# Will this change to a Trainium2 kernel pass its check?

The kernel runs 3 model parts in a row (llama1b, internvit, internlm) on the 8 cores of one Trainium2 chip. It is written with Tile and Bass and kept as a source tree under src/, which a build step joins into one file. The check builds it, runs it in the instruction-level simulator with the race detector on, and compares the outputs with a reference. The source before the change passes.

## The change

~~~diff
--- a/src/common/banks.py
+++ b/src/common/banks.py
@@ -13,4 +13,9 @@
         lane.wait(*(b.free if isinstance(b.free, list) else [b.free]))
         b.free = "held"
         return b
+    def row(self, n):
+        if self.n % 8 + n > 8:
+            self.n += -self.n % 8
+        at = self.n % 8
+        return self.tensor[:, at : at + n, :].rearrange("p b n -> p (b n)")
 
--- a/src/common/config.py
+++ b/src/common/config.py
@@ -13,6 +13,6 @@
     mix: str
     mixT: str
     small: str
-    top: int
+    reads: int
     inv: int
 
--- a/src/common/softmax.py
+++ b/src/common/softmax.py
@@ -1,42 +1,38 @@
 from src.common.names import AF, AXIS, OP
-def groups(c, t):
-    n = 128 * (t + 1 if c.causal else c.tiles)
-    main, out = min(n, 512), []
-    for lo, hi in ((0, main), (main, n)):
-        if hi > lo:
-            per = min(512 // (hi - lo), c.heads)
-            out += [(list(range(h, h + per)), lo, hi) for h in range(0, c.heads, per)]
-    return out, n
 def scores(e, c, t, ready):
     nc, a, pe = e.nc, e.arena, e.pe
     q, k = getattr(a, c.q), getattr(a, c.k)
-    e.at[c.tag + "scores", t] = []
+    n = 128 * (t + 1 if c.causal else c.tiles)
+    flat, banks, marks = e.banks.row(-(-c.heads * n // 512)), [], []
     pe.wait(*ready)
-    banks, n = groups(c, t)
-    for hs, lo, hi in banks:
-        b, w = e.banks.next(pe), hi - lo
-        masked = c.causal and hi == n
-        for i, h in enumerate(hs):
-            o = b.f[:, i * w : (i + 1) * w]
-            ins = nc.tensor.matmul(out=o, lhsT=q[:, h, 128 * t : 128 * t + 128], rhs=k[:, h % k.shape[1], lo:hi], start=True, stop=not masked)
+    for h in range(c.heads):
+        at, end = h * n, h * n + n
+        while at < end:
+            if at % 512 == 0:
+                banks.append(e.banks.next(pe))
+            w = min(end - at, 512 - at % 512)
+            o, masked = banks[-1].f[:, at % 512 : at % 512 + w], c.causal and at + w == end
+            ins = nc.tensor.matmul(out=o, lhsT=q[:, h, 128 * t : 128 * t + 128], rhs=k[:, h % k.shape[1], at - h * n : at - h * n + w], start=True, stop=not masked)
             if masked:
                 ins = nc.tensor.matmul(out=o[:, w - 128 : w], lhsT=a.ident[:], rhs=a.mask[:], start=False, stop=True)
-        e.at[c.tag + "scores", t].append((b, pe.mark(ins), hs, lo, w))
+            at += w
+            if at % 512 == 0 or at == c.heads * n:
+                marks.append(pe.mark(ins))
+    per = min(c.heads, max(1, c.reads // n))
+    e.at[c.tag + "scores", t] = []
+    for h in range(0, c.heads, per):
+        lo, hi = h * n, (h + per) * n
+        used = slice(lo // 512, (hi - 1) // 512 + 1)
+        e.at[c.tag + "scores", t].append((flat[:, lo:hi].rearrange("p (h n) -> p h n", n=n), slice(h, h + per), banks[used], marks[used][-1]))
 def maxima(e, c, t, free=()):
     nc, a, dve = e.nc, e.arena, e.dve
-    z, top = a.z[:, t % 2, 0 : c.heads, 64], getattr(a, c.small)[:, c.top + 2 * c.heads * (t % 2) :]
-    todo = e.at[c.tag + "scores", t]
-    split = todo[-1][3] > 0
+    z = a.z[:, t % 2, 0 : c.heads, 64]
     dve.wait(e.at.get((c.tag + "maxT", t - 2)), e.at.get((c.tag + "max", t - 2)), *free)
-    for b, m, hs, lo, w in todo:
+    for src, hs, banks, m in e.at[c.tag + "scores", t]:
         dve.wait(m)
-        at = (c.heads if lo else 0) + hs[0]
-        dst = top[:, at : at + len(hs)] if split else z[:, hs[0] : hs[-1] + 1]
-        b.free = dve.mark(nc.vector.tensor_reduce(out=dst, in_=b.f[:, 0 : len(hs) * w].rearrange("p (h n) -> p h n", n=w), axis=AXIS.X, op=OP.max, negate=True))
-    if split:
-        dve.wait(b.free)
-        dve.mark(nc.vector.tensor_tensor(out=z, in0=top[:, 0 : c.heads], in1=top[:, c.heads : 2 * c.heads], op=OP.min))
-    e.at[c.tag + "max", t] = dve.last()
+        e.at[c.tag + "max", t] = dve.mark(nc.vector.tensor_reduce(out=z[:, hs], in_=src, axis=AXIS.X, op=OP.max, negate=True))
+        for b in banks:
+            b.free = dve.last()
 def max_rows(e, c, t):
     nc, a, pe, act = e.nc, e.arena, e.pe, e.act
     b = e.banks.next(pe)
--- a/src/internvit/config.py
+++ b/src/internvit/config.py
@@ -1,6 +1,6 @@
 from src.common.config import Attention
 TILES, WIDTH = 5, 1024
-ATTENTION = Attention("2", 2, TILES, False, "ad", q="q2T", k="k2T", v="v2", p="p2T", mix="mix2", mixT="mix2T", small="small2", top=16, inv=24)
+ATTENTION = Attention("2", 2, TILES, False, "ad", q="q2T", k="k2T", v="v2", p="p2T", mix="mix2", mixT="mix2T", small="small2", reads=640, inv=24)
 HALVES = ((0, 2), (2, 5))
 HALF_ROWS = (slice(0, 48), slice(64, 112))
 
--- a/src/llama/config.py
+++ b/src/llama/config.py
@@ -1,4 +1,4 @@
 from src.common.config import Attention
 TILES, WIDTH = 6, 2048
-ATTENTION = Attention("1", 4, TILES, True, "adaa", q="qT", k="kT", v="v", p="pT", mix="mix", mixT="mixT", small="small", top=24, inv=16)
+ATTENTION = Attention("1", 4, TILES, True, "adaa", q="qT", k="kT", v="v", p="pT", mix="mix", mixT="mixT", small="small", reads=1024, inv=16)
 
~~~

## Review

The diff adds Banks.row, which may advance the bank counter, and lets one score row span several banks. This look, from the first hunk, asks how next picks a bank, what it waits for, and how b.free is kept.

~~~text
$ cat -n src/common/banks.py | sed -n '1,40p'
1	from src.common.names import BF, F32
2	class Bank:
3	    def __init__(self, ap):
4	        self.f, self.b, self.free = ap, ap.bitcast(BF), None
5	class Banks:
6	    def __init__(self, nc):
7	        self.tensor = nc.alloc_psum_tensor("banks", [128, 8, 512], F32)
8	        self.ring, self.n = [Bank(self.tensor[:, i, :]) for i in range(8)], 0
9	    def next(self, lane):
10	        b = self.ring[self.n % 8]
11	        assert b.free != "held", f"bank {self.n % 8} is taken again before its reader is known"
12	        self.n += 1
13	        lane.wait(*(b.free if isinstance(b.free, list) else [b.free]))
14	        b.free = "held"
15	        return b
~~~

Lines 9-15 show that next takes ring[n % 8], asserts that it is not held, and waits for its free marks. This grep asks where banks are taken and where they are freed across src.

~~~text
$ grep -rnE 'banks|\.free\b|scores\(|maxima\(|max_rows\(' src
src/llama/tail.py:30:    banks, cols = [e.banks.next(e.pe) for _ in range(2)], [slice(512 * q, 512 * q + 512) for q in range(2)]
src/llama/tail.py:32:    marks = rows.gather(e, *((b, q, pieces(q)) for q, b in enumerate(banks)))
src/llama/tail.py:33:    for q, b in enumerate(banks):
src/llama/tail.py:35:        b.free = e.at["y0", half, q] = dve.mark(nc.vector.tensor_tensor(out=a.y0[rw, cols[q]], in0=b.f[rows.home(rw, q), :], in1=a.x1[rw, cols[q]], op=OP.add))
src/llama/tail.py:54:    banks = [e.banks.next(e.pe) for _ in range(2)]
src/llama/tail.py:55:    marks = rows.gather(e, *((b, q, [piece(t, q) for t in ((0,), (0, 1, 2), (3, 4, 5))[i]]) for q, b in enumerate(banks)))
src/llama/tail.py:57:    for q, b in enumerate(banks):
src/llama/tail.py:60:        b.free = e.at["y0 right", i] = dve.mark(nc.vector.tensor_tensor(out=a.y0[rw, out], in0=b.f[rows.home(rw, q), :], in1=a.x1[rw, out], op=OP.add))
src/llama/front.py:22:        b = e.banks.next(pe)
src/llama/front.py:27:        b.free, e.at["xT", t, h] = scaled(e, out, b.b[:].rearrange("p (k n) -> p k n", n=128), g[:, ks])
src/llama/front.py:35:    b, wq = e.banks.next(pe), view(e.stream.tensor("w_q"), [16, 256])
src/llama/front.py:53:    b.free = e.at["v", t] = act.mark(nc.scalar.activation(out=a.v[:, t, 0, 0:64], in_=b.f[:, 320:384], func=AF.Copy, scale=rs))
src/llama/attention.py:5:def scores(e, t):
src/llama/attention.py:6:    softmax.scores(e, C, t, [e.at["heads", t], e.at["mask"], e.at["pads"]])
src/llama/attention.py:7:def maxima(e, t):
src/llama/attention.py:8:    softmax.maxima(e, C, t)
src/llama/attention.py:9:def max_rows(e, t):
src/llama/attention.py:10:    softmax.max_rows(e, C, t)
src/llama/middle.py:28:        banks = [e.banks.next(e.pe) for _ in range(2)]
src/llama/middle.py:30:        marks = rows.gather(e, *((b, i, pieces(q0 + i)) for i, b in enumerate(banks)))
src/llama/middle.py:31:        for i, b in enumerate(banks):
src/llama/middle.py:34:            b.free = dve.mark(nc.vector.tensor_tensor(out=a.x1[rw, cols[q]], in0=b.f[rows.home(rw, i), :], in1=a.own[rw, cols[q]], op=OP.add))
src/llama/middle.py:35:            act.wait(b.free)
src/llama/hidden.py:5:    w, b = view(e.stream.tensor(key), [16, 256]), e.banks.next(e.pe)
src/llama/rotary.py:26:    b, out = e.banks.next(pe), a.turned[:, t % 2]
src/llama/rotary.py:33:    b.free = e.at["heads", t] = dve.mark(nc.vector.tensor_copy(out=a.qkT[0:64, 2:5, here], in_=heads_of(b.b[64:128, 0:384])))
src/internvit/tail.py:7:    banks, cols = [e.banks.next(pe) for _ in range(2)], [slice(512 * q, 512 * q + 512) for q in range(2)]
src/internvit/tail.py:10:    marks = rows.gather(e, *((b, q, todo(q), (a.bias49, a.y0[:, cols[q]])) for q, b in enumerate(banks)))
src/internvit/tail.py:12:    for q, b in enumerate(banks):
src/internvit/tail.py:14:        b.free = e.at["y1", i] = e.at["y1", i, q] = dve.mark(nc.vector.tensor_tensor(out=a.y1[rw, cols[q]], in0=b.f[rows.home(rw, q), :], in1=a.x1b[rw, cols[q]], op=OP.add))
src/internvit/project.py:13:    banks, ks = [e.banks.next(e.pe) for _ in groups], range(8)
src/internvit/project.py:17:        for b, (i,) in zip(banks, groups):
src/internvit/project.py:21:    for b, parts in zip(banks, groups):
src/internvit/project.py:24:        b.free = []
src/internvit/project.py:27:            b.free += evacuate(e, src, i, u0, u1 - u0, done)
src/internvit/project.py:49:    a, b = e.arena, e.banks.next(e.pe)
src/internvit/project.py:53:    b.free = e.at["v2"] = e.dve.mark(e.dve.copy(a.v2[:, :, :, 0:64], b.b[:, 0:640].rearrange("p (u h n) -> p u h n", u=5, h=2)))
src/internvit/up.py:19:        b = e.banks.next(e.pe)
src/internvit/up.py:23:            b.free = gelu(e, b.f[:, 128 * j : 128 * j + 128], j, 0, m)
src/internvit/up.py:28:        e.at["up banks"] = [e.banks.next(e.pe) for _ in range(4)]
(109 lines in all)
~~~

The first hunk's file showed one eight-bank ring whose banks are freed by marks. This look at the file of the third hunk asks what scores, maxima and their followers take and release.

~~~text
$ cat -n src/common/softmax.py | sed -n '1,80p'
1	from src.common.names import AF, AXIS, OP
2	def groups(c, t):
3	    n = 128 * (t + 1 if c.causal else c.tiles)
4	    main, out = min(n, 512), []
5	    for lo, hi in ((0, main), (main, n)):
6	        if hi > lo:
7	            per = min(512 // (hi - lo), c.heads)
8	            out += [(list(range(h, h + per)), lo, hi) for h in range(0, c.heads, per)]
9	    return out, n
10	def scores(e, c, t, ready):
11	    nc, a, pe = e.nc, e.arena, e.pe
12	    q, k = getattr(a, c.q), getattr(a, c.k)
13	    e.at[c.tag + "scores", t] = []
14	    pe.wait(*ready)
15	    banks, n = groups(c, t)
16	    for hs, lo, hi in banks:
17	        b, w = e.banks.next(pe), hi - lo
18	        masked = c.causal and hi == n
19	        for i, h in enumerate(hs):
20	            o = b.f[:, i * w : (i + 1) * w]
21	            ins = nc.tensor.matmul(out=o, lhsT=q[:, h, 128 * t : 128 * t + 128], rhs=k[:, h % k.shape[1], lo:hi], start=True, stop=not masked)
22	            if masked:
23	                ins = nc.tensor.matmul(out=o[:, w - 128 : w], lhsT=a.ident[:], rhs=a.mask[:], start=False, stop=True)
24	        e.at[c.tag + "scores", t].append((b, pe.mark(ins), hs, lo, w))
25	def maxima(e, c, t, free=()):
26	    nc, a, dve = e.nc, e.arena, e.dve
27	    z, top = a.z[:, t % 2, 0 : c.heads, 64], getattr(a, c.small)[:, c.top + 2 * c.heads * (t % 2) :]
28	    todo = e.at[c.tag + "scores", t]
29	    split = todo[-1][3] > 0
30	    dve.wait(e.at.get((c.tag + "maxT", t - 2)), e.at.get((c.tag + "max", t - 2)), *free)
31	    for b, m, hs, lo, w in todo:
32	        dve.wait(m)
33	        at = (c.heads if lo else 0) + hs[0]
34	        dst = top[:, at : at + len(hs)] if split else z[:, hs[0] : hs[-1] + 1]
35	        b.free = dve.mark(nc.vector.tensor_reduce(out=dst, in_=b.f[:, 0 : len(hs) * w].rearrange("p (h n) -> p h n", n=w), axis=AXIS.X, op=OP.max, negate=True))
36	    if split:
37	        dve.wait(b.free)
38	        dve.mark(nc.vector.tensor_tensor(out=z, in0=top[:, 0 : c.heads], in1=top[:, c.heads : 2 * c.heads], op=OP.min))
39	    e.at[c.tag + "max", t] = dve.last()
40	def max_rows(e, c, t):
41	    nc, a, pe, act = e.nc, e.arena, e.pe, e.act
42	    b = e.banks.next(pe)
43	    pe.wait(e.at[c.tag + "max", t])
44	    for h in range(c.heads):
45	        ins = nc.tensor.transpose(out=b.b[0:65, 128 * h : 128 * h + 128], in_=a.z[:, t % 2, h, :], identity=a.ident[:])
46	    e.at[c.tag + "maxT", t] = pe.mark(ins)
47	    act.wait(e.at[c.tag + "maxT", t], e.at[c.tag + "max", t])
48	    row = getattr(a, c.q)[64:65, :, 128 * t : 128 * t + 128]
49	    b.free = e.at[c.tag + "row", t] = act.mark(nc.scalar.copy(out=row, in_=b.b[64:65, 0 : 128 * c.heads].rearrange("p (h n) -> p h n", h=c.heads)))
50	def weights(e, c, t, free=()):
51	    nc, a, pe, act = e.nc, e.arena, e.pe, e.act
52	    q, k, p = getattr(a, c.q), getattr(a, c.k), getattr(a, c.p)
53	    here, n, per = slice(128 * t, 128 * t + 128), t + 1 if c.causal else c.tiles, 4 // c.heads
54	    pe.wait(e.at[c.tag + "row", t])
55	    act.wait(e.at.get((c.tag + "values", t - 2)), *free)
56	    for r0 in range(0, n, per):
57	        b, rs = e.banks.next(pe), range(r0, min(r0 + per, n))
58	        for i, r in enumerate(rs):
59	            keys = slice(128 * r, 128 * r + 128)
60	            if k.shape[1] == 1:
61	                ins = nc.tensor.matmul(out=b.f[:], lhsT=k[:, 0, keys], rhs=q[:, :, here], start=True, stop=not c.causal or r < t)
62	                if c.causal and r == t:
63	                    ins = nc.tensor.matmul(out=b.f[:], lhsT=a.mask[:], rhs=a.ident[:].unsqueeze(1).broadcast_to([128, 4, 128]), start=False, stop=True)
64	            else:
65	                for h in range(c.heads):
66	                    at = 128 * (c.heads * i + h)
67	                    ins = nc.tensor.matmul(out=b.f[:, at : at + 128], lhsT=k[:, h, keys], rhs=q[:, h, here], start=True, stop=True)
68	        e.at[c.tag + "weights", t] = pe.mark(ins)
69	        act.wait(e.at[c.tag + "weights", t])
70	        src = b.f[:, 0 : 128 * c.heads * len(rs)].rearrange("p (r h n) -> p r h n", h=c.heads, n=128)
71	        b.free = e.at[c.tag + "exp", t] = act.mark(nc.scalar.activation(out=p[:, t % 2, rs.start : rs.stop], in_=src, func=AF.Exp, scale=0.125))
~~~

Those lines showed every score bank held from scores until its reduction in maxima, while the grep was cut at 40 of 109 lines, so its list of bank users is incomplete. Hazards: a skip reaching a held bank, waits in a cycle, a lost free mark, a changed reader of scores or top. This grep asks who calls the three steps and who else reads them.

~~~text
$ grep -rnE '(scores|maxima|max_rows|weights|values)\b|\.top\b|Attention\(|banks\.n\b|small2?\b' src
src/llama/config.py:3:ATTENTION = Attention("1", 4, TILES, True, "adaa", q="qT", k="kT", v="v", p="pT", mix="mix", mixT="mixT", small="small", top=24, inv=16)
src/llama/tail.py:43:        free = [e.at["2values", 4]] if i == 4 else [e.at["r0", "sent"]]
src/llama/front.py:9:    x, ss = e.stream.tensor(("x", t))[:, 0:WIDTH], a.small[:, t : t + 1]
src/llama/front.py:12:    e.at["rs", t] = inv_sqrt(e, a.small[:, 8 + t : 9 + t], ss, 1.0 / WIDTH, e.at["squared", t])
src/llama/front.py:32:    keys_values(e, t)
src/llama/front.py:40:def keys_values(e, t):
src/llama/front.py:51:    rs = a.small[:, 8 + t : 9 + t]
src/llama/attention.py:5:def scores(e, t):
src/llama/attention.py:6:    softmax.scores(e, C, t, [e.at["heads", t], e.at["mask"], e.at["pads"]])
src/llama/attention.py:7:def maxima(e, t):
src/llama/attention.py:8:    softmax.maxima(e, C, t)
src/llama/attention.py:9:def max_rows(e, t):
src/llama/attention.py:10:    softmax.max_rows(e, C, t)
src/llama/attention.py:11:def weights(e, t):
src/llama/attention.py:12:    softmax.weights(e, C, t)
src/llama/attention.py:13:def values(e, t):
src/llama/attention.py:14:    mix.values(e, C, t)
src/llama/middle.py:25:    sq = a.small[rw, 40:44]
src/llama/middle.py:38:    total = dve.mark(nc.vector.tensor_reduce(out=a.small[rw, 44:45], in_=sq, axis=AXIS.X, op=OP.add))
src/llama/middle.py:39:    e.at["rs1", half] = inv_sqrt(e, a.small[rw, 45:46], a.small[rw, 44:45], 1.0 / WIDTH, total, rw)
src/llama/middle.py:42:    e.at["normed1", half] = over_rms(e, e.arena.x1, e.arena.xn, e.arena.small[rw, 45:46], rw, 640, e.at["rs1", half], [e.at.get(("columns", half - 1))])
src/internvit/down.py:9:    free = [e.at["r4", "sent"], e.at["r5", "sent"]] if u else [e.at["2values", 4]]
src/internvit/config.py:3:ATTENTION = Attention("2", 2, TILES, False, "ad", q="q2T", k="k2T", v="v2", p="p2T", mix="mix2", mixT="mix2T", small="small2", top=16, inv=24)
src/internvit/up.py:5:def weights(e):
src/internvit/up.py:11:    e.act.wait(done, e.at["2weights", 4])
src/internvit/up.py:16:    a, w = e.arena, weights(e)
src/internvit/attention.py:4:def scores(e, u):
src/internvit/attention.py:5:    softmax.scores(e, C, u, [m for i in (0, 1) for u0 in (0, 2) for m in e.at["qkv2", i, u0]])
src/internvit/attention.py:6:def maxima(e, u):
src/internvit/attention.py:7:    softmax.maxima(e, C, u, [e.at["1maxT", 5]])
src/internvit/attention.py:8:def max_rows(e, u):
src/internvit/attention.py:9:    softmax.max_rows(e, C, u)
src/internvit/attention.py:10:def weights(e, u):
src/internvit/attention.py:11:    softmax.weights(e, C, u, [e.at["l1", "sent"], e.at["l2", "sent"]])
src/internvit/attention.py:12:def values(e, u):
src/internvit/attention.py:13:    mix.values(e, C, u, [e.at["v2"]], [e.at["v2T"]])
src/schedule.py:44:            e.dve.mark(nc.vector.memset(e.arena.small2[:, 60:61], 0.0))
src/internlm/front.py:8:    ss, mean, rs = a.small2[R, 32:34], a.small2[R, 34:35], a.small2[R, 35:36]
src/common/mix.py:4:def values(e, c, t, ready=(), free=()):
src/common/mix.py:12:    e.at[c.tag + "values", t] = pe.mark(ins)
(69 lines in all)
~~~

The first grep's list stopped in src/internvit/up.py, so other files may take banks. This grep asks for the complete list of takers in src, because each one shifts the position that row sees.

~~~text
$ grep -rnE 'banks\.next|Banks\(' src
src/llama/tail.py:30:    banks, cols = [e.banks.next(e.pe) for _ in range(2)], [slice(512 * q, 512 * q + 512) for q in range(2)]
src/llama/tail.py:54:    banks = [e.banks.next(e.pe) for _ in range(2)]
src/llama/front.py:22:        b = e.banks.next(pe)
src/llama/front.py:35:    b, wq = e.banks.next(pe), view(e.stream.tensor("w_q"), [16, 256])
src/llama/middle.py:28:        banks = [e.banks.next(e.pe) for _ in range(2)]
src/llama/hidden.py:5:    w, b = view(e.stream.tensor(key), [16, 256]), e.banks.next(e.pe)
src/llama/rotary.py:26:    b, out = e.banks.next(pe), a.turned[:, t % 2]
src/internvit/tail.py:7:    banks, cols = [e.banks.next(pe) for _ in range(2)], [slice(512 * q, 512 * q + 512) for q in range(2)]
src/internvit/project.py:13:    banks, ks = [e.banks.next(e.pe) for _ in groups], range(8)
src/internvit/project.py:49:    a, b = e.arena, e.banks.next(e.pe)
src/internvit/up.py:19:        b = e.banks.next(e.pe)
src/internvit/up.py:28:        e.at["up banks"] = [e.banks.next(e.pe) for _ in range(4)]
src/internvit/middle.py:7:    a, rw, banks = e.arena, ROWS[i], [e.banks.next(e.pe) for _ in range(2)]
src/internlm/down.py:11:        w, banks = view(e.stream.tensor(("w3", "down", q)), [8, 512]), [e.banks.next(e.pe) for _ in places]
src/internlm/tail.py:3:    nc, a, pe, b = e.nc, e.arena, e.pe, e.banks.next(e.pe)
src/internlm/up.py:8:    b = e.banks.next(e.pe)
src/common/mix.py:7:    b = e.banks.next(pe)
src/common/mix.py:22:    b = e.banks.next(e.pe)
src/common/turn.py:13:        b = e.banks.next(e.pe)
src/common/warm.py:4:    b = e.banks.next(e.pe)
src/common/warm.py:9:    a, b = e.arena, e.banks.next(e.pe)
src/common/vectors.py:31:    a, b = e.arena, e.banks.next(e.pe)
src/common/env.py:16:        self.banks = Banks(nc)
src/common/matmul.py:10:    b = e.banks.next(e.pe)
src/common/softmax.py:17:        b, w = e.banks.next(pe), hi - lo
src/common/softmax.py:42:    b = e.banks.next(pe)
src/common/softmax.py:57:        b, rs = e.banks.next(pe), range(r0, min(r0 + per, n))
~~~

The greps gave the attention wrappers and 27 lines with a bank taker or the ring's creation, not the order of calls. From src/schedule.py:44, this look asks in which order scores, maxima and other bank users are emitted, which decides whether a skipped counter meets a held bank.

~~~text
$ cat -n src/schedule.py | sed -n '1,80p'
1	from concourse import mybir
2	from src import orders, steps
3	from src.common import consts, rank0, vectors, warm
4	from src.common.env import Env
5	from src.common.names import BF
6	from src.common.sections import section
7	from src.internlm import plan as lm_plan
8	from src.internvit import plan as iv_plan
9	from src.llama import plan, rotary
10	FIRST_LOADS = 13
11	def start(e):
12	    loads = [*plan.loads(e.ins), *iv_plan.loads(e.ins), *lm_plan.loads(e.ins)]
13	    e.stream.want(*loads[:FIRST_LOADS])
14	    vectors.load_gains(e, ["llama1b_g_a"], e.nc.scalar)
15	    warm.start(e, 12)
16	    rotary.load(e, 0)
17	    e.nc.scalar.preload_act_table_set(steps.EXP)
18	    rotary.load(e, 1)
19	    consts.fill(e)
20	    rotary.load(e, 2)
21	    return loads[FIRST_LOADS:]
22	def in_flight(*parts):
23	    return [way + part for way in ("got_", "sent_") for part in parts]
24	def run(tc, ins, outs):
25	    e = Env(tc, ins, outs)
26	    nc = tc.nc
27	    e.y = rank0.buffers(nc, BF)
28	    queues = {mybir.EngineType.SP, mybir.EngineType.Activation}
29	    with tc.manual_schedule(engines=queues):
30	        with section(e, "main", ["load32", "load33", "load34"]):
31	            held = start(e)
32	            pid = nc.sync.partition_id()
33	            steps.run_early(e, orders.ATTENTION1 + " " + orders.HIDDEN, pid, held)
34	            steps.run_late(e, orders.HAND_OVER)
35	            steps.run_late(e, orders.LAYER2)
36	        rank0.store(e, nc.sync, pid, "y0", (1, 6))
37	        with section(e, "layer2", ["load36", *in_flight("y1a", "y1b")]):
38	            steps.run_late(e, orders.LAYER2B)
39	        rank0.store(e, nc.sync, pid, "y0", (0, 6), rank0.RIGHT)
40	        rank0.store(e, nc.sync, pid, "y0", (0, 1))
41	        rank0.store(e, nc.sync, pid, "y1a")
42	        rank0.store(e, nc.sync, pid, "y1b")
43	        with section(e, "layer3", in_flight("y2a", "y2b")):
44	            e.dve.mark(nc.vector.memset(e.arena.small2[:, 60:61], 0.0))
45	            steps.run_late(e, orders.LAYER3)
46	        for side in range(2):
47	            rank0.store_side(e, nc.sync, pid, side)
~~~

The order of calls is still open. The taker list names src/common/mix.py:7 and 22; this look asks how many banks values and its follower take, when they are released, and by which mark.

~~~text
$ cat -n src/common/mix.py | sed -n '1,50p'
1	from src.common.matmul import share
2	from src.common.names import OP
3	from src.common.turn import turn
4	def values(e, c, t, ready=(), free=()):
5	    nc, a, pe, dve = e.nc, e.arena, e.pe, e.dve
6	    p, v, n = getattr(a, c.p), getattr(a, c.v), t + 1 if c.causal else c.tiles
7	    b = e.banks.next(pe)
8	    pe.wait(e.at[c.tag + "exp", t], *ready)
9	    for h in range(c.heads):
10	        for r in range(n):
11	            ins = nc.tensor.matmul(out=b.f[:, 65 * h : 65 * h + 65], lhsT=p[:, t % 2, r, h, :], rhs=v[:, r, h % v.shape[2], :], start=r == 0, stop=r == n - 1)
12	    e.at[c.tag + "values", t] = pe.mark(ins)
13	    o = b.f[:, 0 : 65 * c.heads].rearrange("p (h n) -> p h n", h=c.heads)
14	    at = c.inv + c.heads * (t % 2)
15	    inv = getattr(a, c.small)[:, at : at + c.heads].unsqueeze(2)
16	    dve.wait(e.at[c.tag + "values", t], e.at.get((c.tag + "mix", t - 2)))
17	    dve.wait(dve.mark(nc.vector.reciprocal(out=inv, in_=o[:, :, 64:65])), e.at.get((c.tag + "mixT", t - 2)), *free)
18	    halves, heads = (lambda x: x.rearrange("p (e j) n -> p e j n", e=2)), getattr(a, c.mix)[:, t % 2].rearrange("p (j e) n -> p e j n", e=2)
19	    b.free = e.at[c.tag + "mix", t] = dve.mark(nc.vector.tensor_tensor(out=heads, in0=halves(o[:, :, 0:64]), in1=halves(inv).broadcast_to([128, 2, c.heads // 2, 64]), op=OP.mult))
20	def columns(e, c, t):
21	    a, dve, mix, mixT = e.arena, e.dve, getattr(e.arena, c.mix), getattr(e.arena, c.mixT)
22	    b = e.banks.next(e.pe)
23	    e.pe.wait(e.at[c.tag + "mix", t])
24	    n = c.heads // 2
25	    e.at[c.tag + "mixT", t] = turn(e, b, [mix[:, t % 2, 2 * j : 2 * j + 2, :] for j in range(n)])
26	    dve.wait(e.at[c.tag + "mixT", t], e.at.get((c.tag + "part", t - 2, "pe")))
27	    b.free = e.at[c.tag + "mixed", t] = dve.mark(dve.copy(mixT[:, t % 2], b.b[:, 0 : 128 * n].rearrange("p (j n) -> p j n", j=n)))
28	def output(e, c, t, wo, part, ready=(), free=()):
29	    mixT = getattr(e.arena, c.mixT)
30	    e.pe.wait(e.at[c.tag + "mixed", t], *ready)
31	    for q, lane in enumerate(c.out_lanes):
32	        cols = slice(512 * q, 512 * q + 512)
33	        pairs = [(mixT[:, t % 2, j, :], wo[:, j, cols]) for j in range(c.heads // 2)]
34	        e.at[c.tag + "part", t, "pe"], e.at[c.tag + "part", t, q] = share(e, pairs, part[:, cols], e.act if lane == "a" else e.dve, free)
~~~

schedule.py runs orders.ATTENTION1, HIDDEN and later lists, and mix.py frees each of its two banks itself. The emission order stays open; from schedule.py:33-35 this look asks for the contents of src/orders.py.

~~~text
$ grep -rnE . src/orders.py
1:ATTENTION1 = """
2:    f0 F0 q0 f1 F1 k0 R0 Q1 h0 H0 R1 F2 f2 F3 f3 S0 h1 Q2 D0 H1 F4 f4 M0 R2 Q3 h2 H2 S1 S2 D1 T0 M1 Q4 R3 D2 h3 H3 V0 M2 T1 X0 S3 D3 V1
3:    T2 R4 W0 X1 V2 W1 X2 F5 f5 W2 h4 q5 H4 M3 k5 S4 R5 D4 T3 h5 V3 H5 M4 X3 A0 E0 w3 W3 B0 T4 S5 D5 V4 M5 X4 T5 W4 V5 X5 W5"""
4:HIDDEN = "G0 G1 G2 A1 E1 G3 g4 B1 u4 G5 G6 G7 I0 I1 I2 I3 I4 I5 I6 I7"
5:HAND_OVER = "L1 L2 L3 L4 L5 a0 n0 R0 p0 r2 a1 n1 r3 r4 p1 b0"
6:LAYER2 = "r5 Q0 R3 Q1 v0 S0 D0 S1 S2"
7:LAYER2B = """
8:    M0 D1 T0 M1 D2 S3 T1 D3 S4 M2 D4 V0 M3 T2 V1 T3 X0 V2 M4 W0 X1 V3 T4 X2 W1 X3 V4 W2 X4
9:    W3 W4 Y0 Y1 r8 N0 r9 r10 P0 N1 r11 P1 r12 U0 r13 G0 b1 U1 Z0 y0 U2 U3 z0 Y2 b2 G1 G2 G3 G4 K0 Z1 b3 K1 Z2 b4 K2"""
10:LAYER3 = "K3 J0 J1 O0 b5 O1 b6"
~~~

The order lists are now printed; schedule.py:33-35, 38 and 45 pass them to src/steps.py. This look asks how the tokens of such a list become calls of scores and maxima.

~~~text
$ grep -rnE . src/steps.py
1:from src.common import consts, rank0, vectors, warm
2:from src.internlm import down as lm_down
3:from src.internlm import front as lm_front
4:from src.internlm import tail as lm_tail
5:from src.internlm import up as lm_up
6:from src.internvit import attention as iv_attention
7:from src.internvit import down as iv_down
8:from src.internvit import fold as iv_fold
9:from src.internvit import front as iv_front
10:from src.internvit import middle as iv_middle
11:from src.internvit import project as iv_project
12:from src.internvit import tail as iv_tail
13:from src.internvit import up as iv_up
14:from src.llama import attention, front, hidden, middle, rotary, tail
15:EARLY = {
16:    "F": front.columns, "f": front.factors, "Q": front.project, "q": front.queries, "k": front.keys_values, "R": rotary.products,
17:    "h": rotary.sums, "H": rotary.heads, "S": attention.scores, "D": attention.maxima,
18:    "M": attention.max_rows, "T": attention.weights, "V": attention.values, "X": attention.columns, "W": attention.output,
19:    "A": middle.residual, "E": middle.scale, "B": middle.spread, "G": lambda e, j: hidden.run(e, 0, j), "I": lambda e, j: hidden.run(e, 1, j),
20:    "g": lambda e, j: hidden.gate(e, 0, j), "u": lambda e, j: hidden.up(e, 0, j), "w": warm.keep,
21:}
22:LATE = {
23:    "L": tail.left, "a": tail.sum_left, "n": iv_front.norm, "p": iv_front.spread, "R": lambda e, i: (tail.right(e, 2 * i), tail.right(e, 2 * i + 1)), "r": tail.right, "Y": tail.sum_right,
24:    "Q": iv_project.run, "v": iv_project.value_rows, "S": iv_attention.scores, "D": iv_attention.maxima, "M": iv_attention.max_rows,
25:    "T": iv_attention.weights, "V": iv_attention.values, "X": iv_attention.columns, "W": iv_attention.output,
26:    "N": iv_middle.norm, "P": iv_middle.spread, "U": iv_up.run, "G": iv_down.run, "Z": iv_tail.run,
27:    "b": rank0.part, "w": warm.keep, "y": lm_front.norm, "z": lm_front.spread, "K": lm_up.run, "J": lm_down.run, "O": lm_tail.run,
28:}
29:EXP, GELU, SILU = "natural_log_exp_and_others", "gelu_apprx_tanh_and_others", "silu_and_others"
30:def after_early(e, step, pid, held):
31:    if step == "F0":
32:        for t in (3, 4, 5):
33:            rotary.load(e, t)
34:    elif step == "k0":
35:        consts.picker(e)
36:    elif step == "F3":
37:        vectors.load_biases(e)
38:        vectors.load_gains(e, [n for n in vectors.GAINS if n != "llama1b_g_a"], e.nc.sync)
39:    elif step == "Q2":
40:        consts.bias_rows(e)
(100 lines in all)
~~~

The orders show LAYER2 ending with S0 D0 S1 S2 and LAYER2B opening with M0 before D1. With three banks per row, S1 at ring 3 pushes S2 to ring 0, and M0 then meets held ring 3; this occurs if S0 starts at ring 0. From the llama taker lines, this grep asks how many banks each llama step takes.

~~~text
$ grep -rnE '^def (left|right|sum_|residual|scale|spread|run|gate|up|queries|project|columns|products|heads)|next\(|turn\w*\(|share\(|^ +for (q0|half|h|q|_) in .*:$|(left|right|gate|up|queries|half|product|spread)\w*\(e|ranges?\(' src/llama
src/llama/tail.py:12:    pairs = [(e.arena.hid[:, j, 128 * t : 128 * t + 128], w[:, j, :], e.stream.mark["w_down", q]) for j in range(8)]
src/llama/tail.py:13:    e.at["down"], done = share(e, pairs, dst, (e.act, e.dve)[q % 2], free)
src/llama/tail.py:15:def left(e, t):
src/llama/tail.py:16:    for q in range(2):
src/llama/tail.py:18:def send_left(e, i):
src/llama/tail.py:20:    e.exchange.send(f"l{i}", a.recvL[:, lo:hi, :], a.partL[:, lo:hi, :], [a.recvL, a.partL], [e.at["left", hi, q] for q in range(2)], **rows.BY_ROWS)
src/llama/tail.py:27:def sum_left(e, half):
src/llama/tail.py:30:    banks, cols = [e.banks.next(e.pe) for _ in range(2)], [slice(512 * q, 512 * q + 512) for q in range(2)]
src/llama/tail.py:36:def right(e, n):
src/llama/tail.py:45:def send_right(e, lo, hi):
src/llama/tail.py:48:    after = [e.at["right", hi - 1, q] for q in range(2)] + [e.at["l1", "got"]]
src/llama/tail.py:50:def sum_right(e, i):
src/llama/tail.py:54:    banks = [e.banks.next(e.pe) for _ in range(2)]
src/llama/front.py:17:def columns(e, t):
src/llama/front.py:20:    block, g = x.rearrange("p (f k) -> p k f", k=16), vectors.gain(e, "llama1b_g_a")
src/llama/front.py:21:    for h in range(2):
src/llama/front.py:22:        b = e.banks.next(pe)
src/llama/front.py:24:        turned = turn(e, b, [block[:, 8 * h + k, :] for k in range(8)])
src/llama/front.py:27:        b.free, e.at["xT", t, h] = scaled(e, out, b.b[:].rearrange("p (k n) -> p k n", n=128), g[:, ks])
src/llama/front.py:30:def project(e, t):
src/llama/front.py:31:    queries(e, t)
src/llama/front.py:33:def queries(e, t):
src/llama/front.py:35:    b, wq = e.banks.next(pe), view(e.stream.tensor("w_q"), [16, 256])
src/llama/front.py:36:    for k in range(16):
src/llama/front.py:44:    for k in range(16):
src/llama/plan.py:7:        ("w_q", lambda s: [(view(s, [16, 256])[:, 8 * i : 8 * i + 8], features(w("q")[:, :], 16)[:, 8 * i : 8 * i + 8]) for i in range(2)]),
src/llama/plan.py:10:        *(x(t) for t in range(2, 6)),
src/llama/plan.py:13:    for j in range(0, 8, 2):
src/llama/plan.py:16:    return out + [(("w_down", q), lambda s, q=q: down(s, q)) for q in range(4)]
src/llama/attention.py:15:def columns(e, t):
src/llama/attention.py:28:    after = [e.at["1part", t, q] for q in range(4)]
src/llama/middle.py:16:    for t in range(TILES):
src/llama/middle.py:20:def residual(e, half):
src/llama/middle.py:26:    cols = [slice(512 * q, 512 * q + 512) for q in range(4)]
src/llama/middle.py:27:    for q0 in (0, 2):
src/llama/middle.py:28:        banks = [e.banks.next(e.pe) for _ in range(2)]
src/llama/middle.py:29:        pieces = lambda q: [(3 * half + s, recv[:, s, cols[q]], e.at[f"o{3 * half + s}", "got"]) for s in range(3)]
src/llama/middle.py:40:def scale(e, half):
src/llama/middle.py:43:def spread(e, half):
src/llama/middle.py:49:        return scaled(e, a.hs[:, half, k0 : k0 + 8, :], b.b[:].rearrange("p (k n) -> p k n", k=8)[:, :, 0:48], g[:, k0 : k0 + 8])[0]
(58 lines in all)
~~~

The llama lines showed two banks per front.columns, four per middle.residual and two per sum_left; each left runs q in range(2) over share. They did not show spread's count. For the held-bank hazard, S0's position in LAYER2 follows Q0 and Q1, so this look at src/internvit/project.py asks how many banks each project run and value_rows take.

~~~text
$ cat -n src/internvit/project.py | sed -n '1,54p'
1	from src.common import vectors
2	from src.common.stream import view
3	from src.common.matmul import chain
4	from src.common.names import AF, OP
5	from src.common.turn import turn
6	from src.internvit.config import HALVES, TILES
7	def run(e, half):
8	    w, hT = view(e.stream.tensor("w2_qkv"), [8, 384]), e.arena.h2Tb if half else e.arena.h2Ta
9	    u0, u1 = HALVES[half]
10	    n, per = 128 * (u1 - u0), 16 * (u1 - u0)
11	    pairs = lambda i, ks: [(w[:, k, 128 * i : 128 * i + 128], hT[:, :, per * k : per * (k + 1)]) for k in ks]
12	    groups = [[2], [0], [1]] if half else [[0, 1], [2]]
13	    banks, ks = [e.banks.next(e.pe) for _ in groups], range(8)
14	    e.pe.wait(e.stream.mark["w2_qkv"])
15	    if half:
16	        e.pe.wait(e.at["h21a", "got"])
17	        for b, (i,) in zip(banks, groups):
18	            chain(e, b.f[:, 0:n], pairs(i, range(4)), stop=False)
19	        ks = range(4, 8)
20	    e.pe.wait(e.at[f"h2{half}", "got"])
21	    for b, parts in zip(banks, groups):
22	        for c, i in enumerate(parts):
23	            done = chain(e, b.f[:, c * n : (c + 1) * n], pairs(i, ks), start=not half)
24	        b.free = []
25	        for c, i in enumerate(parts):
26	            src = b.f[:, c * n : (c + 1) * n].rearrange("p (r u i) -> p r u i", r=8, i=16)
27	            b.free += evacuate(e, src, i, u0, u1 - u0, done)
28	    e.at["qkv2", half] = done
29	def evacuate(e, src, i, u0, n, done):
30	    nc, a = e.nc, e.arena
31	    bias = vectors.bias(e, "internvit_b_" + "qkv"[i])
32	    if i < 2:
33	        dst = a.k2T if i else a.q2T
34	        spans = [(e.act, slice(0, 64), dst[0:64, 0]), (e.dve, slice(64, 128), dst[0:64, 1])]
35	    else:
36	        spans = [(e.act, slice(0, 128), a.v2T[:])]
37	    marks = []
38	    for lane, rw, dst in spans:
39	        lane.wait(done, e.at["ones2"])
40	        o = dst[:, 128 * u0 : 128 * (u0 + n)].rearrange("p (u r i) -> p r u i", r=8, i=16)
41	        if lane is e.act:
42	            ins = nc.scalar.activation(out=o, in_=src[rw], func=AF.Identity, bias=bias[rw, :])
43	        else:
44	            ins = nc.vector.tensor_scalar(out=o, in0=src[rw], scalar1=bias[rw, :], scalar2=None, op0=OP.add)
45	        marks.append(lane.mark(ins))
46	    e.at["qkv2", i, u0] = marks
47	    return marks
48	def value_rows(e, _=0):
49	    a, b = e.arena, e.banks.next(e.pe)
50	    e.pe.wait(*e.at["qkv2", 2, 0], *e.at["qkv2", 2, 2])
51	    e.at["v2T"] = turn(e, b, [a.v2T[:, 128 * u : 128 * u + 128] for u in range(TILES)])
52	    e.dve.wait(e.at["v2T"])
53	    b.free = e.at["v2"] = e.dve.mark(e.dve.copy(a.v2[:, :, :, 0:64], b.b[:, 0:640].rearrange("p (u h n) -> p u h n", u=5, h=2)))
~~~

Q0 takes two banks, Q1 three and value_rows one. That does not yet settle S0's ring position, because hooks in src/steps.py, vectors.py:31, warm.py, turn.py:13, hidden.run and right may also take banks. This grep asks who calls those, and in which helper the takers sit.

~~~text
$ grep -rnE 'warm\.[a-z]+\(|consts\.[a-z_]+\(e|vectors\.(load_|rows|turn|spread|place)\w*\(|import .*turn|turn_\w+\(|^def (keep|start|turn\w*|load_\w+|share|right|gate|up|columns|blocks)|[^.](gate|up|down)\(e|range\(0, (8|16|n)|step (==|in) |\[e\.banks\.next\(e\.pe\) for _ in places|places =' src
src/llama/tail.py:9:def down(e, t, q, dst, free=()):
src/llama/tail.py:17:        e.at["left", t, q] = down(e, t, q, e.arena.partL[:, t - 1, 512 * q : 512 * q + 512])
src/llama/tail.py:36:def right(e, n):
src/llama/tail.py:44:    e.at["right", i, q] = down(e, max(i - 1, 0), 2 * min(i, 1) + q, dst, free)
src/llama/front.py:5:from src.common.turn import scaled, turn
src/llama/front.py:17:def columns(e, t):
src/llama/plan.py:13:    for j in range(0, 8, 2):
src/llama/attention.py:15:def columns(e, t):
src/llama/hidden.py:10:def gate(e, half, j):
src/llama/hidden.py:12:def up(e, half, j):
src/llama/hidden.py:20:    gate(e, half, j)
src/llama/hidden.py:21:    up(e, half, j)
src/llama/rotary.py:2:from src.common.turn import turn
src/internvit/project.py:5:from src.common.turn import turn
src/internvit/attention.py:14:def columns(e, u):
src/schedule.py:11:def start(e):
src/schedule.py:14:    vectors.load_gains(e, ["llama1b_g_a"], e.nc.scalar)
src/schedule.py:15:    warm.start(e, 12)
src/schedule.py:19:    consts.fill(e)
src/internlm/down.py:11:        w, banks = view(e.stream.tensor(("w3", "down", q)), [8, 512]), [e.banks.next(e.pe) for _ in places]
src/common/mix.py:3:from src.common.turn import turn
src/common/mix.py:20:def columns(e, c, t):
src/common/turn.py:2:def turn(e, bank, pieces, width=128):
src/common/turn.py:9:def columns(e, src, rows, blocks, ready, evacuate):
src/common/warm.py:1:def start(e, n):
src/common/warm.py:8:def keep(e, n):
src/common/stream.py:45:def blocks(w):
src/common/vectors.py:12:def load_gains(e, names, queue):
src/common/vectors.py:23:def load_biases(e):
src/common/vectors.py:30:def turn_biases(e):
src/common/matmul.py:8:def share(e, pairs, dst, lane, free=()):
src/common/softmax.py:56:    for r0 in range(0, n, per):
src/steps.py:31:    if step == "F0":
src/steps.py:34:    elif step == "k0":
src/steps.py:35:        consts.picker(e)
src/steps.py:36:    elif step == "F3":
src/steps.py:37:        vectors.load_biases(e)
src/steps.py:38:        vectors.load_gains(e, [n for n in vectors.GAINS if n != "llama1b_g_a"], e.nc.sync)
src/steps.py:39:    elif step == "Q2":
src/steps.py:40:        consts.bias_rows(e)
(60 lines in all)
~~~

The last grep showed warm.keep, turn.columns and vectors.turn_biases as helpers, and steps.py:40 as its last printed hook; it did not show who calls turn_biases or the body of steps.py:41-100. The held-bank hazard is therefore weighed with S0 of LAYER2 likely starting at ring 5. The question for the check is whether this placement holds and the multi-bank reductions are accepted.

## Verdict

1. The change packs heads across consecutive PSUM banks, reduces each head's row in one read (several heads share a read where c.reads allows it), and lets Banks.row skip to ring 0.
2. Range: row counts 1, 2, 3, 4, 5, 6 for llama and 3 for internvit fit the eight-bank tensor. Each n is a multiple of 128, so the masked last piece is at least 128 wide.
3. Order: formerly one mark guarded one bank. Now marks[used][-1] is the last spanned bank's mark on the same PE lane. A bank shared by two heads keeps the later DVE mark. That lane marks cover earlier work is likely, since the lane class was not read.
4. Readers: max_rows waits for the max mark set by the last reduction; the second step through top is gone.
5. Main risk: banks.py line 11 asserts against a held bank. LAYER2 ends with S0 D0 S1 S2, and LAYER2B opens with M0 D1. If S0 starts at ring 0, S1 takes 3-5, S2 skips to 0-2, and M0 meets held 3. Other starts avoid this.
6. Counting the order lists with the takers read, S0 likely starts at ring 5, S1 at 0, S2 at 3, M0 at 6; T0 then takes 7, 0, 1 after D1. In ATTENTION1, S1 and S2 with a skip span at most seven.
7. Open: hooks in steps.py after line 40, the spread counts, and acceptance of a read across banks. They weigh less than the count.

Forecast: passes.

## The check

~~~text
tile_stack_llama1b_internvit_internlm.py: 50 modules, 1484 lines
Relative error of output 0 in the simulator: 4.035e-03
Relative error of output 1 in the simulator: 5.367e-03
Relative error of output 2 in the simulator: 6.607e-03
1 passed
~~~

## What the pass rests on

The check passed, so the ring never met a held bank and reads across banks were accepted. The safety of those reads rests on marks[used][-1] in src/common/softmax.py, since maxima waits for that one mark before it reads all the spanned banks. The question is whether anything else orders the last bank's matmuls before the reduction.

In scores, marks[used][-1] is the PE mark of the last bank that a reduction reads, and maxima waits for it on DVE. With marks[used][0] the wait covers the first spanned bank alone. For t = 1 in llama, four heads of 256 columns fill two banks and one reduction reads both. The matmuls of the second bank then have no order against the DVE read: between S1 and D1 the order list holds S2, and maxima takes no later PE mark. The kernel should fail with a data race on the PSUM tensor banks.

~~~diff
--- a/src/common/softmax.py
+++ b/src/common/softmax.py
@@ -23,7 +23,7 @@
     for h in range(0, c.heads, per):
         lo, hi = h * n, (h + per) * n
         used = slice(lo // 512, (hi - 1) // 512 + 1)
-        e.at[c.tag + "scores", t].append((flat[:, lo:hi].rearrange("p (h n) -> p h n", n=n), slice(h, h + per), banks[used], marks[used][-1]))
+        e.at[c.tag + "scores", t].append((flat[:, lo:hi].rearrange("p (h n) -> p h n", n=n), slice(h, h + per), banks[used], marks[used][0]))
 def maxima(e, c, t, free=()):
     nc, a, dve = e.nc, e.arena, e.dve
     z = a.z[:, t % 2, 0 : c.heads, 64]
~~~

Data race: the race detector should report the DVE tensor_reduce of maxima against a PE matmul of scores in the second spanned PSUM bank, likely first at llama t = 1.

~~~text
tile_stack_llama1b_internvit_internlm.py: 50 modules, 1484 lines
E   concourse.bass_interp.WorkerRaceCondition: Worker process crashed during simulation: 1 (exit code 1), 2 (exit code 1), 3 (exit code 1), 4 (exit code 1), 5 (exit code 1), 6 (exit code 1), 7 (exit code 1), 8 (exit code 1)
E   Worker 1 raised bass_rust.PsumBankConflict: PSUM bank conflict (core 0): DVE READ(banks) and the earlier PE WRITE(banks) both use PSUM bank 5, partitions 0-31, and nothing orders them: the earlier instruction is PE instruction #249 and engine DVE is only synchronized with PE instructions through #245. Two engines may not access one 2048-byte PSUM bank within the same 32-partition quadrant at the same time, reads included and whether or not their bytes overlap (here partitions 0-127 on PE and 0-127 on DVE): the bank is one single-ported RAM per partition and the hardware does not arbitrate. On trn2 the NEFF runs to completion and NRT reports TRAINIUM_NC_ERROR_TYPE_PSUM_COLLISION (NRT_EXEC_COMPLETED_WITH_ERR, code 1004), a colliding read can return corrupted data and a colliding Activation or DVE write is mostly dropped; measured for every pairing of a PE write, an Activation read or write and a DVE read or write in one block, clean across quadrants and across banks. Order the two with a semaphore wait, or put them on different banks. (neuron-cc's scheduler fences such pairs, in a 
E   Prior Instruction I-668 :  PE Matmult out=[dt.float32@banks_set+2944:[[4096, 128], [1, 128]]] in=[dt.bfloat16@timed_kernel/mask_110_set:[[128, 128], [1, 128]], dt.bfloat16@timed_kernel/ident_109_set:[[128, 128], [1, 128]]] start_tensor_calc=False stop_tensor_calc=True tile_size=(128, 128) tile_position=(0, 0)  update:S[pe]++1 layer=timed_kernel
E   Current Instruction I-683 : DVE TensorReduce wait:S[pe]>=21 out=[dt.bfloat16@timed_kernel/z_114_set+324:[[520, 128], [65, 4]]] in=[dt.float32@banks_set+2048:[[4096, 128], [256, 4], [1, 256]]] op=AluOpType.max axis=AxisListType.X negate=True  update:S[dve]++1 layer=timed_kernel
E   Prior WRITE AP: PhysicalAccessPattern(ap=[[4096, 128], [1, 128]], offset=2944, dtype=dt.float32, dynamic_ap_info=None, memref='banks', memsetref='banks_set', shape_register=None, bass_ap=None)
E   Current READ AP: PhysicalAccessPattern(ap=[[4096, 128], [256, 4], [1, 256]], offset=2048, dtype=dt.float32, dynamic_ap_info=None, memref='banks', memsetref='banks_set', shape_register=None, bass_ap=None)
E   Prior Instruction Traceback:
E     File "test_sim_stack_llama1b_internvit_internlm.py", line 1161, in test_tile_stack_llama1b_internvit_internlm
E       _rtest()
E     File "test_sim_stack_llama1b_internvit_internlm.py", line 867, in test_tile_stack_llama1b_internvit_internlm
E       _ret = tile_stack_llama1b_internvit_internlm_kernel(tc, ins, outs)
E     File "src/main.py:6, in tile_stack_llama1b_internvit_internlm_kernel
E       schedule__run(tc, ins, outs)
E     File "src/schedule.py:33, in schedule__run
E       steps__run_early(e, orders__ATTENTION1 + " " + orders__HIDDEN, pid, held)
E     File "src/steps.py:95, in steps__run_early
E       steps__EARLY[step[0]](e, int(step[1]))
E     File "src/llama/attention.py:6, in llama_attention__scores
E       common_softmax__scores(e, llama_config__ATTENTION, t, [e.at["heads", t], e.at["mask"], e.at["pads"]])
E     File "src/common/softmax.py:17, in common_softmax__scores
E       ins = nc.tensor.matmul(out=o[:, w - 128 : w], lhsT=a.ident[:], rhs=a.mask[:], start=False, stop=True)
E   Current Instruction Traceback:
E     File "test_sim_stack_llama1b_internvit_internlm.py", line 1161, in test_tile_stack_llama1b_internvit_internlm
E       _rtest()
E     File "test_sim_stack_llama1b_internvit_internlm.py", line 867, in test_tile_stack_llama1b_internvit_internlm
E       _ret = tile_stack_llama1b_internvit_internlm_kernel(tc, ins, outs)
E     File "src/main.py:6, in tile_stack_llama1b_internvit_internlm_kernel
E       schedule__run(tc, ins, outs)
E     File "src/schedule.py:33, in schedule__run
E       steps__run_early(e, orders__ATTENTION1 + " " + orders__HIDDEN, pid, held)
E     File "src/steps.py:95, in steps__run_early
E       steps__EARLY[step[0]](e, int(step[1]))
E     File "src/llama/attention.py:8, in llama_attention__maxima
E       common_softmax__maxima(e, llama_config__ATTENTION, t)
E     File "src/common/softmax.py:33, in common_softmax__maxima
E       e.at[c.tag + "max", t] = dve.mark(nc.vector.tensor_reduce(out=z[:, hs], in_=src, axis=common_names__AXIS.X, op=common_names__OP.max, negate=True))
E   (The other workers' errors are in this exception's `raised`, and on stderr.)
1 failed
~~~

## Why

In src/common/softmax.py, scores stores marks[used][-1], the PE mark of the last bank that a reduction reads, and maxima waits for it on DVE before the tensor_reduce over those banks. With marks[used][0] instead, the reduction waited for S[pe]>=21 and read banks from offset 2048, while the mask matmul at offset 2944, in bank 5, was unordered: PsumBankConflict, inside WorkerRaceCondition. The passing run differs in that index alone. No run isolates the skip in Banks.row; that S0 of LAYER2 starts at ring 5 remains an estimate. In the source before the change and in the version that passed, each score reduction waited for a PE mark set after the last matmul into the last bank it read; with the first of two banks' marks, the run failed.

Read before the verdict: src/common/banks.py:1-40, src/common/softmax.py:1-80, src/schedule.py:1-80, src/common/mix.py:1-50, src/internvit/project.py:1-54.
